# Will this change to a Trainium2 kernel pass its check?

The kernel runs 3 model parts in a row (gptneo, difft, gpt2xl) on the 8 cores of one Trainium2 chip. It is written with Tile and Bass and kept as a source tree under src/, which a build step joins into one file. The check builds it, runs it in the instruction-level simulator with the race detector on, and compares the outputs with a reference. The source before the change passes.

## The change

~~~diff
--- a/src/schedule.py
+++ b/src/schedule.py
@@ -60,18 +60,21 @@
             steps.insert(4, (own_in.load, 0))
             steps.insert(8, (own_in.load, 1))
             steps.insert(11, (exchange.attn_fold, 0))
+            steps.append((exchange.attn_centre, 0))
         if t == 4:
             steps = [
-                (qkv.queries, 4), (exchange.attn_centre, 0), (qkv.keys, 4), (exchange.attn_norm, 0, False), (attn.scores, 3), (qkv.values, 4), (attn.weights, 3), (attn.mix, 3), (oproj.tile, 3)
+                (qkv.queries, 4), (exchange.attn_norm, 0, False), (qkv.keys, 4), (attn.scores, 3), (qkv.values, 4), (attn.weights, 3), (attn.mix, 3),
+                (oproj.tile, 3),
             ]
         n = go(k, at, n, *steps)
     return n
 def feed(k, at, n):
     up, down = (lambda g, j: (ffn.up, g, j)), (lambda g, u: (ffn.down, g, u))
     n = go(
-        k, at, n, (attn.scores, 4), up(0, 0), (attn.weights, 4), (attn.mix, 4), (exchange.attn_fold, 1), (oproj.tile, 4),
-        (load, lambda k, end: dplan.attention_loads(k, end) + xplan.qkv_loads(k, end), ("o", 4)), (exchange.attn_centre, 1), up(0, 1), (exchange.attn_norm, 1, True),
-        up(0, 2), (exchange.attn_fold, 2), up(0, 3), (exchange.attn_centre, 2), up(1, 0), (exchange.attn_norm, 2, True), *(up(1, j) for j in range(1, 4)), *(up(2, j) for j in range(4)),
+        k, at, n, (attn.scores, 4), up(0, 0), (attn.weights, 4), (exchange.attn_fold, 1), (attn.mix, 4), (exchange.attn_centre, 1), (oproj.tile, 4),
+        (load, lambda k, end: dplan.attention_loads(k, end) + xplan.qkv_loads(k, end), ("o", 4)), (exchange.attn_norm, 1, True), up(0, 1), up(0, 2),
+        (exchange.attn_fold, 2), up(0, 3), (exchange.attn_centre, 2), up(1, 0), (exchange.attn_norm, 2, True),
+        *(up(1, j) for j in range(1, 4)), *(up(2, j) for j in range(4)),
         (load, dplan.gate_loads, ("up", 2)),
     )
     q, kk = 0, 1
@@ -87,7 +90,8 @@
     up, down = (lambda g, c: (dffn.up, g, c)), (lambda g, u: (dffn.down, g, u))
     n = go(
         k, at, n, (dqkv.heads, 1, q), (dqkv.heads, 1, kk), (dqkv.turn, 1, q), (dqkv.values, 1), (neo_out.last,), (dex.attn_fold, 0), (dqkv.turn, 1, kk),
-        (dqkv.heads, 2, q), (rows.prepare, 0, k.m.y0T[:], E["d3"]), (dattn.scores, 1), (dex.attn_norm, 0, False), (rows.publish, 0, k.m.y0T[:]), (dattn.weights, 1), (dattn.turn, 1),
+        (dqkv.heads, 2, q), (rows.prepare, 0, k.m.y0T[:], E["d3"]), (dattn.scores, 1), (dex.attn_norm, 0, False), (rows.publish, 0, k.m.y0T[:]),
+        (dattn.weights, 1), (dattn.turn, 1),
         (dqkv.heads, 2, kk), (dattn.scores, 2), (dattn.mix, 1), (dqkv.turn, 2, q), (dqkv.values, 2), (load, xplan.first_keys, ("dv", 2)),
         (dattn.weights, 2), (dattn.out, 1), (doproj.tile, 1), (dattn.turn, 2), (dqkv.turn, 2, kk), (dattn.mix, 2), up(0, 0), (dattn.out, 2),
         (doproj.tile, 2), up(0, 1), (own.fetch,), (dattn.scores, 3), up(0, 2), up(0, 3), (dattn.weights, 3), (dattn.turn, 3), down(0, 0),
@@ -96,8 +100,8 @@
     )
     return go(
         k, at, n, up(1, 0), (dex.attn_fold, 2), (xenter.norm, True), up(1, 1), (dex.attn_norm, 2, False), (xenter.pick,), (xqkv.project,),
-        (load, xplan.value_load, ("xq",)), up(1, 2), *((xkeys.turn, u) for u in range(6, 9)), up(1, 3), *((xkeys.turn, u) for u in range(9, 12)),
-        (own.fetch,), (xattn.scores,), (xattn.softmax,), (load, xplan.up_load), down(1, 0), down(1, 1), down(1, 2), (xattn.mix,), (load, xplan.down_loads),
+        (load, xplan.value_load, ("xq",)), *((xkeys.turn, u) for u in range(6, 12)), (own.fetch,), (xattn.scores,), (xattn.softmax,),
+        (load, xplan.up_load), up(1, 2), up(1, 3), (xattn.mix,), (load, xplan.down_loads), down(1, 0), down(1, 1), down(1, 2),
         (xblocks.oproj,), *(down(1, u) for u in range(3, 6)), (xex.attn_out,), up(2, 0), (rows.arrived, 0), (dex.fold_out, 1), up(2, 1), up(2, 2),
         (rows.prepare, 1, k.m.y1T[:, :, :48], E["e1"]), (rows.publish, 1, k.m.y1T[:, :, :48]), up(2, 3), (xblocks.up,), *(down(2, u) for u in range(3)),
         (rows.arrived, 1),
~~~

## Review

The change reorders step lists in src/schedule.py: attn_fold, attn_centre and attn_norm of the gptneo exchange, and the up, down and xkeys.turn steps around xattn. Nothing else has been printed yet. What does the file's unchanged step order look like, and what do go and load do with each step?

~~~text
$ cat -n src/schedule.py | sed -n '1,80p'
1	from src import layout, sections
2	from src.common import consts, own, rows, stream
3	from src.common.ctx import G
4	from src.difft import attn as dattn
5	from src.difft import exchange as dex
6	from src.difft import ffn as dffn
7	from src.difft import oproj as doproj
8	from src.difft import plan as dplan
9	from src.difft import prep as dprep
10	from src.difft import qkv as dqkv
11	from src.gpt2xl import attn as xattn
12	from src.gpt2xl import blocks as xblocks
13	from src.gpt2xl import enter as xenter
14	from src.gpt2xl import exchange as xex
15	from src.gpt2xl import keys as xkeys
16	from src.gpt2xl import plan as xplan
17	from src.gpt2xl import qkv as xqkv
18	from src.gptneo import attn, exchange, ffn, norm_in, oproj, own_in, plan, qkv
19	from src.gptneo import config as neo
20	from src.gptneo import out as neo_out
21	from src.loads import J
22	from src.order import E
23	def run(k):
24	    layout.take(k)
25	    with sections.section(k):
26	        at = {}
27	        n = front(k, at)
28	        n = feed(k, at, n)
29	        n = difft(k, at, n)
30	        gpt2xl(k, at, n)
31	        sections.finish(k)
32	    sections.store(k)
33	def go(k, at, n, *steps):
34	    for step, *args in steps:
35	        after = step(k, at, n, *args)
36	        n = n if after is None else after
37	    return n
38	def load(k, at, n, make, *slots):
39	    stream.issue(k, J, make(k, *([(k.s.gfull[at[j] % G], at[j] // G + 1)] for j in slots)))
40	def front(k, at):
41	    first, rest = plan.loads(k, consts.loads(k))
42	    stream.issue(k, J, first)
43	    k.pid = k.sp.partition_id()
44	    stream.issue(k, J, rest(dplan.small(k) + xplan.small(k)))
45	    k.act.preload_act_table_set(own.TABLE)
46	    consts.fill(k)
47	    n = go(k, at, 0, (norm_in.stats, 0))
48	    consts.build(k)
49	    n = go(k, at, n, (norm_in.scale, 0), (norm_in.turn, 0, 0), (norm_in.turn, 0, 1))
50	    for t in range(neo.T):
51	        steps = [
52	            (norm_in.stats, t + 1), (qkv.queries, t), (attn.scores, t - 1), (norm_in.scale, t + 1), (qkv.keys, t), (norm_in.turn, t + 1, 0),
53	            (attn.weights, t - 1), (qkv.values, t), (attn.mix, t - 1), (norm_in.turn, t + 1, 1), (oproj.tile, t - 1),
54	        ]
55	        steps = [s for s in steps if 0 <= s[1] < neo.T]
56	        if t == 2:
57	            steps += [(consts.vectors, i) for i in range(5)]
58	        if t == 3:
59	            steps.insert(2, (consts.settle,))
60	            steps.insert(4, (own_in.load, 0))
61	            steps.insert(8, (own_in.load, 1))
62	            steps.insert(11, (exchange.attn_fold, 0))
63	        if t == 4:
64	            steps = [
65	                (qkv.queries, 4), (exchange.attn_centre, 0), (qkv.keys, 4), (exchange.attn_norm, 0, False), (attn.scores, 3), (qkv.values, 4), (attn.weights, 3), (attn.mix, 3), (oproj.tile, 3)
66	            ]
67	        n = go(k, at, n, *steps)
68	    return n
69	def feed(k, at, n):
70	    up, down = (lambda g, j: (ffn.up, g, j)), (lambda g, u: (ffn.down, g, u))
71	    n = go(
72	        k, at, n, (attn.scores, 4), up(0, 0), (attn.weights, 4), (attn.mix, 4), (exchange.attn_fold, 1), (oproj.tile, 4),
73	        (load, lambda k, end: dplan.attention_loads(k, end) + xplan.qkv_loads(k, end), ("o", 4)), (exchange.attn_centre, 1), up(0, 1), (exchange.attn_norm, 1, True),
74	        up(0, 2), (exchange.attn_fold, 2), up(0, 3), (exchange.attn_centre, 2), up(1, 0), (exchange.attn_norm, 2, True), *(up(1, j) for j in range(1, 4)), *(up(2, j) for j in range(4)),
75	        (load, dplan.gate_loads, ("up", 2)),
76	    )
77	    q, kk = 0, 1
78	    return go(
79	        k, at, n, (own.fetch,), (dprep.cut,), *(down(0, u) for u in range(4)), (dprep.tables,), *(down(1, u) for u in range(5)), (dex.enter_fold, 0), down(1, 5),
80	        (dex.enter_norm, 0, False), down(1, 6), down(1, 7), *(down(2, u) for u in range(4)), (dqkv.heads, 0, q), (dqkv.heads, 0, kk),
~~~

The step order was shown up to line 80: go runs steps in listed order, while load takes a semaphore count from at[j] of a named slot. The exchange steps attn_fold, attn_centre and attn_norm of src/gptneo/exchange are moved by the change. Which engines, tiles and semaphores does each of them use, according to the source file of that module?

~~~text
$ cat -n src/gptneo/exchange.py | sed -n '1,80p'
1	from src.common import exchange, own, rows
2	from src.common.ctx import ALU
3	from src.gptneo.config import A, B_DOWN, B_M, C, D, G_M, GROUPS
4	from src.order import E, Q
5	def tokens(tiles):
6	    return slice(tiles[0] * A, (tiles[-1] + 1) * A)
7	def send(k, tiles, x, n, rx):
8	    rows.complete(k.pool, k, n)
9	    src, read = exchange.buffer(k, x)
10	    t0, nt = tiles[0], len(tiles)
11	    exchange.scatter_rows(k, src[:, :nt, :], k.m.recv[:, t0 : t0 + nt, :], rx, read, A)
12	def attn_fold(k, at, n, g):
13	    m, s = k.m, k.s
14	    e, q = E[f"o{g}"], Q[f"o{g}"]
15	    x = m.res[:, :, tokens(GROUPS[g])]
16	    if e == 0:
17	        k.pe.wait_ge(s.res, 2)
18	        k.dve.wait_ge(s.res, 2)
19	    ps = own.fold(k, e, (getattr(s, f"a2a_o{g}"), exchange.SENDERS), [m.recv[:, t, :] for t in GROUPS[g]], m.sel16, D, C, A)
20	    own.add(k, e, x, ps, x)
21	    own.sums(k, e, q, x, 128, C, mean=True)
22	def attn_centre(k, at, n, g):
23	    own.centred(k, E[f"o{g}"], Q[f"o{g}"], k.m.res[:, :, tokens(GROUPS[g])], 128, C, D)
24	def attn_norm(k, at, n, g, load):
25	    m, s = k.m, k.s
26	    e, q = E[f"o{g}"], Q[f"o{g}"]
27	    x = m.res[:, :, tokens(GROUPS[g])]
28	    w = x.shape[2]
29	    own.rstd(k, e, q, w, 128, D, True, load)
30	    h, sent = own.buffer(k, q)
31	    own.apply(k, e, q, h[:, : C * w].rearrange("p (c t) -> p c t", c=C), 128, C, m.vc1[:, G_M : G_M + C], m.vc1[:, B_M : B_M + C])
32	    bias = m.vc1[:, B_DOWN : B_DOWN + C].unsqueeze(2).to_broadcast([128, C, w])
33	    k.dve.tensor_tensor(out=x, in0=x, in1=bias, op=ALU.add).then_inc(s.res, 1)
34	    k.pool.wait_ge(s.ex_v, own.DVE * (e + 1))
35	    exchange.gather(k, h[:, : C * w], hT(k, g).rearrange("p r c t -> p r (c t)"), getattr(s, f"ag_h{g}"), sent)
36	def hT(k, g):
37	    return (k.m.hT0, k.m.hT1, k.m.hT2)[g][:]
~~~

The module calls own.fold, own.add, own.sums, own.centred, own.rstd and own.apply, with counts taken from the E and Q tables of src/order.py. Hazards to settle: shared PSUM bank of own, order-derived counts, res aliasing. How does src/common/own.py order these?

~~~text
$ cat -n src/common/own.py | sed -n '1,80p'
1	from src.common.chunks import chunk
2	from src.common.ctx import ACT, ALU, AX
3	PE, DVE, NORM = 3, 10, 3
4	TABLE = "natural_log_exp_and_others"
5	def fetch(k, at, n):
6	    k.act.preload_act_table_set(TABLE)
7	def buffer(k, q):
8	    h, sent = ((k.m.hown0, k.s.txh0), (k.m.hown1, k.s.txh1))[q % 2]
9	    if q >= 2:
10	        k.dve.wait_ge(sent, 16 * (q // 2))
11	    return h, sent
12	def fold(k, e, rx, parts, sel, width, chunks, a, alone=False):
13	    p = width // chunks
14	    pe, s = k.pe, k.s
15	    pe.wait_ge(*rx)
16	    if e:
17	        pe.wait_ge(s.ex_v, DVE * e - 3)
18	    n = len(parts)
19	    out = k.bank[7][:p, : chunks * n * a].rearrange("p (c t) -> p c t", c=chunks)
20	    for t, rows in enumerate(parts):
21	        for c in range(chunks):
22	            last = pe.matmul(out[:, c, t * a : t * a + a], chunk(rows, width, c), sel, start=True, stop=True)
23	    last.then_inc(s.ex_pe, PE if alone else 1)
24	    return out
25	def add(k, e, out, psum, res, alone=False):
26	    k.dve.wait_ge(k.s.ex_pe, PE * e + 1)
27	    k.dve.tensor_tensor(out=out, in0=res, in1=psum, op=ALU.add).then_inc(k.s.ex_v, DVE if alone else 1)
28	def shaped(t, p, chunks, n):
29	    return t[:p, : chunks * n].rearrange("p (c t) -> p c t", c=chunks)
30	def totals(k, count, p, lo, hi):
31	    k.pe.wait_ge(k.s.ex_v, count[1])
32	    k.pe.matmul(k.bank[7][:p, lo:hi], k.m.ones[:p, :p], k.m.ex_st[:p, lo:hi], start=True, stop=True).then_inc(k.s.ex_pe, count[0])
33	def sums(k, e, q, x, p, chunks, mean):
34	    s, act, dve, m = k.s, k.act, k.dve, k.m
35	    n = x.shape[2]
36	    src = x
37	    if not mean:
38	        src = shaped(m.ex_sq, p, chunks, n)
39	        act.wait_ge(s.ex_v, DVE * e + 1)
40	        act.activation(out=src, in_=x, func=ACT.Square).then_inc(s.ex_a, 1)
41	        dve.wait_ge(s.ex_a, NORM * q + 1)
42	    dve.wait_ge(s.ex_v, DVE * e + 1)
43	    dve.tensor_reduce(out=m.ex_st[:p, :n], in_=src.rearrange("p c t -> p t c"), axis=AX.X, op=ALU.add).then_inc(s.ex_v, 1)
44	def centred(k, e, q, x, p, chunks, width):
45	    s, act, dve, m = k.s, k.act, k.dve, k.m
46	    n = x.shape[2]
47	    ta, sq = shaped(m.ex_ta, p, chunks, n), shaped(m.ex_sq, p, chunks, n)
48	    totals(k, (1, DVE * e + 2), p, 0, n)
49	    dve.wait_ge(s.ex_pe, PE * e + 2)
50	    dve.tensor_scalar(out=m.ex_mm[:p, :n], in0=k.bank[7][:p, :n], scalar1=1.0 / width, scalar2=None, op0=ALU.mult).then_inc(s.ex_v, 1)
51	    dve.wait_ge(s.ex_v, DVE * e + 3)
52	    dve.tensor_tensor(out=ta, in0=x, in1=m.ex_mm[:p, :n].unsqueeze(1).to_broadcast([p, chunks, n]), op=ALU.subtract).then_inc(s.ex_v, 1)
53	    act.wait_ge(s.ex_v, DVE * e + 4)
54	    act.activation(out=sq, in_=ta, func=ACT.Square).then_inc(s.ex_a, 1)
55	    dve.wait_ge(s.ex_a, NORM * q + 1)
56	    dve.tensor_reduce(out=m.ex_st[:p, :n], in_=sq.rearrange("p c t -> p t c"), axis=AX.X, op=ALU.add).then_inc(s.ex_v, 1)
57	def rstd(k, e, q, n, p, width, mean, load):
58	    s, act, m = k.s, k.act, k.m
59	    totals(k, (1, DVE * e + 5) if mean else (2, DVE * e + 2), p, 0, n)
60	    if load:
61	        fetch(k, None, None)
62	    act.wait_ge(s.ex_pe, PE * e + 3)
63	    act.activation(out=m.ex_ln[:p, :n], in_=k.bank[7][:p, :n], func=ACT.Ln, scale=1.0 / width, bias=m.eps[:p, 0:1]).then_inc(s.ex_a, 1)
64	    act.wait_ge(s.ex_a, NORM * q + 2)
65	    act.activation(out=m.ex_rs[:p, :n], in_=m.ex_ln[:p, :n], func=ACT.Exp, scale=-0.5).then_inc(s.ex_a, 1)
66	def gained(k, e, x, p, chunks, gain):
67	    n = x.shape[2]
68	    ta = shaped(k.m.ex_ta, p, chunks, n)
69	    k.pool.wait_ge(k.s.ex_v, DVE * e + 1)
70	    k.pool.tensor_tensor(out=ta, in0=x, in1=gain.unsqueeze(2).to_broadcast([p, chunks, n]), op=ALU.mult).then_inc(k.s.ex_g, 1)
71	def apply(k, e, q, h, p, chunks, gain, bias):
72	    s, dve, m = k.s, k.dve, k.m
73	    n = h.shape[2]
74	    over_t = lambda ap: ap.unsqueeze(2).to_broadcast([p, chunks, n])
75	    ta, tb = shaped(m.ex_ta, p, chunks, n), shaped(m.ex_sq, p, chunks, n)
76	    dve.wait_ge(s.ex_a, NORM * q + 3)
77	    dve.tensor_tensor(out=tb, in0=ta, in1=m.ex_rs[:p, :n].unsqueeze(1).to_broadcast([p, chunks, n]), op=ALU.mult).then_inc(s.ex_v, 2)
78	    dve.wait_ge(s.ex_v, DVE * e + 7)
79	    dve.tensor_tensor(out=ta, in0=tb, in1=over_t(gain), op=ALU.mult).then_inc(s.ex_v, 1)
80	    dve.wait_ge(s.ex_v, DVE * e + 8)
~~~

The tables E and Q come from src/order.py, imported in line 4 of src/gptneo/exchange.py. Is the order of the exchange steps fixed there by hand, or is it derived from the step lists that the change edits?

~~~text
$ cat -n src/order.py | sed -n '1,60p'
1	ROWS = ("o0", "o1", "o2", "d0", "d1", "d2", "d3", "p0", "p1", "e0", "p2", "x0", "e1", "e2", "x1")
2	E = {name: i for i, name in enumerate(ROWS)}
3	Q = {name: i for i, name in enumerate(r for r in ROWS if r[0] != "e" and r not in ("d3", "x1"))}
~~~

The order table is fixed by hand, o0 e=0, o1 e=1, o2 e=2, and own.py uses one bank 7 and shared ex_ tiles with cumulative counts. Bank 7 is written by own.fold and own.totals. Bank 7 and the other PSUM banks could also be used by steps that the change now places between fold, centre and norm. Where are the banks used throughout src?

~~~text
$ grep -rnE 'bank\[|bank =|psum|\bG =|G, ' src
src/gptneo/own_in.py:13:    ps = k.bank[7][:].bitcast(BF16)[:, : 8 * T * A].rearrange("p (c t) -> p c t", c=8)
src/gptneo/norm_in.py:36:    bank = k.bank[b][:].bitcast(BF16)
src/gptneo/norm_in.py:39:        last = pe.transpose(bank[:, j * 128 : j * 128 + 128], m.xn[:].rearrange("t (p c) -> t c p", c=C)[:, c, :], m.identb[:])
src/gptneo/norm_in.py:48:        src, gain, bias = bank[:, j * 128 : j * 128 + 128], m.vc1[:, G_A + c : G_A + c + 1], m.vc1[:, B_A + c : B_A + c + 1]
src/gptneo/attn.py:15:        out = k.bank[4 + hh]
src/gptneo/attn.py:22:        dve.reduce_max(out=m.mx[:, hh : hh + 1], in_=k.bank[4 + hh][:, :w], axis=AX.X).then_inc(s.at_v, 1)
src/gptneo/attn.py:29:            out=m.p[:, hh, :w], in_=k.bank[4 + hh][:, :w], func=ACT.Exp, scale=SCALE, bias=m.nm[:, hh : hh + 1], accum_out=m.rs[:, hh : hh + 1]
src/gptneo/attn.py:41:    pT = k.bank[6][:].bitcast(BF16)
src/gptneo/attn.py:67:                k.bank[b][:, hh * 128 : hh * 128 + 128], m.v[:, first + j, hh * E : hh * E + E], m.pT[:, hh, j, :], start=j == 0, stop=j == nk - 1
src/gptneo/attn.py:74:    act.activation(out=out[:].rearrange("p h e -> p (h e)"), in_=k.bank[b][:, : H * 128], func=ACT.Copy).then_inc(s.gfree[b], 1)
src/gptneo/ffn.py:25:        out = k.bank[b][:, i * w : i * w + w].rearrange("p (r t) -> p r t", r=8)
src/gptneo/ffn.py:34:            in_=k.bank[b][:, i * w : i * w + w].rearrange("p (r t a) -> p r t a", r=8, t=nt),
src/gptneo/ffn.py:54:        last = pe.matmul(k.bank[b][:], hid[:, c, :], m.dn[:, c, cb * 512 : cb * 512 + 512], start=c == 0, stop=c == M - 1)
src/gptneo/qkv.py:11:        out = k.bank[n % G][:, (part * H + hh) * 128 : (part * H + hh + 1) * 128]
src/gptneo/qkv.py:29:    bank = k.bank[n % G]
src/gptneo/qkv.py:33:    act.activation(out=q[:].rearrange("p h e -> p (h e)"), in_=bank[:, : H * 128], func=ACT.Copy)
src/gptneo/qkv.py:35:        out=m.kT[:, :, t * 128 : t * 128 + 128], in_=bank[:, H * 128 :].rearrange("p (h e) -> p h e", h=H), func=ACT.Copy
src/gptneo/qkv.py:47:        last = pe.matmul(k.bank[b][:, : H * E], h[:, c, :], m.wv[:, c, :], start=c == 0, stop=c == C - 1)
src/gptneo/qkv.py:50:    dve.tensor_copy(out=m.v[:, t, :], in_=k.bank[b][:, : H * E]).then_inc(s.gfree[b], 1)
src/gptneo/oproj.py:21:            last = pe.matmul(k.bank[b][:], mix[:, hh, :], m.wo[:, hh, cb * 512 : cb * 512 + 512], start=hh == 0, stop=hh == H - 1)
src/common/ctx.py:9:G = 4
src/common/arena.py:15:    k.psum = k.nc.alloc_psum_tensor("psum", [128, 8 * 512], F32)
src/common/arena.py:16:    k.bank = [k.psum[:, b * 512 : b * 512 + 512] for b in range(8)]
src/common/arena.py:18:    return [t[:] for t in (*k.placed, k.psum)]
src/common/rows.py:10:    src = k.bank[b][: out.shape[0], :width]
src/common/rows.py:26:        bank = k.bank[b][:].bitcast(BF16)
src/common/rows.py:29:            last = pe.transpose(bank[:tok, j * p : j * p + p], yT[:, c0 + j, :], k.m.identb[:p, :p])
src/common/rows.py:36:        src = bank[:tok, : here * p].rearrange("t (c p) -> t p c", p=p)
src/common/consts.py:12:    t[:, MASK_D : MASK_D + 128] = np.where(j > i, NEG, 0)
src/common/consts.py:13:    t[:, MASK_F : MASK_F + 128] = np.where(j <= i, NEG, 0)
src/common/consts.py:77:    ps = k.bank[7][:].bitcast(BF16)[:width, :n]
src/common/own.py:19:    out = k.bank[7][:p, : chunks * n * a].rearrange("p (c t) -> p c t", c=chunks)
src/common/own.py:25:def add(k, e, out, psum, res, alone=False):
src/common/own.py:27:    k.dve.tensor_tensor(out=out, in0=res, in1=psum, op=ALU.add).then_inc(k.s.ex_v, DVE if alone else 1)
src/common/own.py:32:    k.pe.matmul(k.bank[7][:p, lo:hi], k.m.ones[:p, :p], k.m.ex_st[:p, lo:hi], start=True, stop=True).then_inc(k.s.ex_pe, count[0])
src/common/own.py:50:    dve.tensor_scalar(out=m.ex_mm[:p, :n], in0=k.bank[7][:p, :n], scalar1=1.0 / width, scalar2=None, op0=ALU.mult).then_inc(s.ex_v, 1)
src/common/own.py:63:    act.activation(out=m.ex_ln[:p, :n], in_=k.bank[7][:p, :n], func=ACT.Ln, scale=1.0 / width, bias=m.eps[:p, 0:1]).then_inc(s.ex_a, 1)
src/difft/attn.py:15:        out = k.bank[4 + hh]
src/difft/attn.py:20:        dve.reduce_max(out=st("mx")[:, hh : hh + 1], in_=k.bank[4 + hh][:, :w], axis=AX.X).then_inc(s.ds_v, 1)
src/difft/attn.py:28:            out=p[:, hh, :w], in_=k.bank[4 + hh][:, :w], func=ACT.Exp, scale=SCALE, bias=st("nm")[:, hh : hh + 1], accum_out=st("rs")[:, hh : hh + 1]
(86 lines in all)
~~~

The second half of the change moves xkeys.turn before up 1 2 and up 1 3, and moves down 1 0 to 1 2 behind xattn.mix. What slots, banks and semaphores does the step xkeys.turn use?

~~~text
$ cat -n src/gpt2xl/keys.py | sed -n '1,60p'
1	from src.common.ctx import BF16, G
2	from src.common.stream import landed
3	from src.gpt2xl.config import B
4	from src.loads import J
5	SLOTS = B * 2 // 8
6	def turn(k, at, n, u):
7	    at["keys", u] = n
8	    m, s, pe = k.m, k.s, k.pe
9	    if u % (SLOTS // 2) == 0:
10	        for half in range(2):
11	            landed(pe, k, J[f"x_k{u * 2 // SLOTS}{half}"])
12	    b = n % G
13	    pe.wait_ge(s.gfree[b], n // G)
14	    bank = k.bank[b][:].bitcast(BF16)
15	    for i in range(8):
16	        last = pe.transpose(bank[:, i * 128 : i * 128 + 128], m.x_k[:, u * 8 + i, :], m.identb[:])
17	    last.then_inc(s.gfull[b], 1)
18	    eng = k.dve if n % 2 else k.act
19	    copy = eng.tensor_copy if n % 2 else eng.copy
20	    eng.wait_ge(s.gfull[b], n // G + 1)
21	    copy(out=m.x_k[:, u * 8 : u * 8 + 8, :].rearrange("p i s -> p (i s)"), in_=bank[:]).then_inc(s.gfree[b], 1)
22	    return n + 1
~~~

The xattn steps scores, softmax and mix change their distance to the difft up and down steps. Which banks, slots and waits does the source of gpt2xl attn contain, and which fixed orders does it assume?

~~~text
$ cat -n src/gpt2xl/attn.py | sed -n '1,80p'
1	from src.common.ctx import ACT, ALU, AX, BF16, G
2	from src.common.stream import landed
3	from src.gpt2xl.config import B, E, H, HP
4	from src.gpt2xl.config import PAIRS as J2
5	from src.gpt2xl.config import SCALE
6	from src.gpt2xl.keys import SLOTS
7	from src.loads import J
8	def quadrants():
9	    return [(slice(64 * u + 32 * hp, 64 * u + 32 * hp + 32), u, hp) for u in range(2) for hp in range(HP)]
10	def scores(k, at, n):
11	    m, s, pe, act, dve = k.m, k.s, k.pe, k.act, k.dve
12	    dve.memset(m.ptd[:], 0.0).then_inc(s.xa_v, 1)
13	    pe.wait_ge(s.q_v, 6)
14	    for u in (at["keys", SLOTS - 2], at["keys", SLOTS - 1]):
15	        pe.wait_ge(s.gfree[u % G], u // G + 1)
16	    for i in range(4 * J2):
17	        out = k.bank[4 + i // 32][:, i % 32 * 16 : i % 32 * 16 + 16]
18	        last = pe.matmul(out, m.x_k[:, i, :], m.qd[:, i // 4 * 2 : i // 4 * 2 + 2, :, :], start=True, stop=True)
19	    last.then_inc(s.xa_pe, 1)
20	    all_ = k.psum[:, 4 * 512 : 7 * 512].rearrange("p (i u h r) -> p i u h r", u=2, h=H, r=2)
21	    kept = m.x_s[:].rearrange("p (i r) -> p i r", r=2)
22	    act.wait_ge(s.xa_pe, 1)
23	    for q, u, hp in quadrants():
24	        act.activation(out=kept[q], in_=all_[q, :, u, 2 * hp, :], func=ACT.Identity, scale=m.half[q, 0:1]).then_inc(s.xa_a, 1)
25	    for i, (q, u, hp) in enumerate(quadrants()):
26	        dve.wait_ge(s.xa_a, i + 1)
27	        last = dve.scalar_tensor_tensor(out=kept[q], in0=all_[q, :, u, 2 * hp + 1, :], scalar=m.half[q, 1:2], in1=kept[q], op0=ALU.mult, op1=ALU.add)
28	    last.then_inc(s.xa_v, 1)
29	    pe.wait_ge(s.xa_v, 2)
30	    rows = m.x_s[:].rearrange("p (j r) -> p r j", r=8)
31	    for r in range(8):
32	        pe.transpose(k.bank[4 + r // 4][:J2, r % 4 * 128 : r % 4 * 128 + 128], rows[:, r, :], m.ident[:])
33	    for u in range(2):
34	        for hp in range(HP):
35	            col = (u * HP + hp) * 2
36	            last = pe.matmul(k.bank[6][:J2, col : col + 2], m.kd[:, hp, u::2], m.hsel[:], start=True, stop=True)
37	    last.then_inc(s.xa_pe, 1)
38	def softmax(k, at, n):
39	    m, s, act, dve = k.m, k.s, k.act, k.dve
40	    W = 2 * H
41	    past = k.psum[:J2, 4 * 512 : 6 * 512].rearrange("j (r g t) -> j g r t", r=8, g=W)
42	    me = k.bank[6][:J2, :W]
43	    dve.wait_ge(s.xa_pe, 2)
44	    dve.tensor_reduce(out=m.x_mx[:], in_=past, axis=AX.XY, op=ALU.max).then_inc(s.xa_v, 1)
45	    dve.wait_ge(s.xa_v, 3)
46	    dve.tensor_tensor(out=m.x_m2[:], in0=m.x_mx[:], in1=me, op=ALU.max).then_inc(s.xa_v, 1)
47	    dve.wait_ge(s.xa_v, 4)
48	    dve.tensor_scalar(out=m.x_nm[:], in0=m.x_m2[:], scalar1=-SCALE, scalar2=None, op0=ALU.mult).then_inc(s.xa_v, 1)
49	    dve.wait_ge(s.xa_v, 5)
50	    dve.scalar_tensor_tensor(out=m.x_t[:], in0=me, scalar=SCALE, in1=m.x_nm[:], op0=ALU.mult, op1=ALU.add).then_inc(s.xa_v, 1)
51	    act.wait_ge(s.xa_v, 5)
52	    for g in range(W):
53	        last = act.activation(
54	            out=m.x_p[:, :, g, :], in_=past[:, g], func=ACT.Exp, scale=SCALE, bias=m.x_nm[:, g : g + 1], accum_out=m.x_r[:, g : g + 1]
55	        )
56	    last.then_inc(s.xa_a, 1)
57	    act.wait_ge(s.xa_v, 6)
58	    act.activation(out=m.x_es[:], in_=m.x_t[:], func=ACT.Exp).then_inc(s.xa_a, 1)
59	    dve.wait_ge(s.xa_a, 6)
60	    dve.tensor_tensor(out=m.x_den[:], in0=m.x_r[:], in1=m.x_es[:], op=ALU.add).then_inc(s.xa_v, 1)
61	    dve.wait_ge(s.xa_v, 7)
62	    dve.reciprocal(out=m.x_ri[:], in_=m.x_den[:]).then_inc(s.xa_v, 1)
63	    dve.wait_ge(s.xa_v, 8)
64	    ri = m.x_ri[:].unsqueeze(1).unsqueeze(3).to_broadcast([J2, 8, W, 16])
65	    dve.tensor_tensor(out=m.x_p[:], in0=m.x_p[:], in1=ri, op=ALU.mult).then_inc(s.xa_v, 1)
66	    dve.tensor_tensor(out=m.x_psf[:], in0=m.x_es[:], in1=m.x_ri[:], op=ALU.mult).then_inc(s.xa_v, 1)
67	    dve.wait_ge(s.xa_v, 10)
68	    dve.tensor_copy(out=m.x_psx[:], in_=m.x_psf[:].unsqueeze(2).to_broadcast([J2, W, E])).then_inc(s.xa_v, 1)
69	def mix(k, at, n):
70	    m, s, pe, act, dve = k.m, k.s, k.pe, k.act, k.dve
71	    pT = k.bank[6][:].bitcast(BF16)
72	    me = pT[:, 8 * J2 : 12 * J2].rearrange("p (g u j) -> p g j u", g=HP, u=2)
73	    pe.wait_ge(s.xa_v, 9)
74	    for r in range(8):
75	        pe.transpose(pT[:, r * J2 : r * J2 + J2], m.x_p[:, r].rearrange("j g t -> j (g t)"), m.identb[:J2, :J2])
76	    pe.wait_ge(s.xa_v, 11)
77	    for hp in range(HP):
78	        for u in range(2):
79	            col, g = (8 + hp * 2 + u) * J2, u * H + 2 * hp
80	            last = pe.transpose(pT[:, col : col + J2], m.x_psx[:, g : g + 2, :].rearrange("j g e -> j (g e)"), m.identb[:J2, :J2])
~~~

The difft steps up 1 2, up 1 3 and down 1 0 to 1 2 are moved around the xattn steps and around xplan.up_load and xplan.down_loads. Which slots, activation tiles and semaphores do they use in the source of difft ffn?

~~~text
$ cat -n src/difft/ffn.py | sed -n '1,80p'
1	from src.common import exchange, rows
2	from src.common.ctx import ACT, ALU, G
3	from src.common.stream import landed
4	from src.difft.config import A, C, GROUPS, M
5	from src.difft.exchange import hT, send
6	from src.loads import J
7	from src.order import E
8	def up(k, at, n, g, c2):
9	    at["gu", g, c2] = n
10	    m, s, pe, act, dve = k.m, k.s, k.pe, k.act, k.dve
11	    h = hT(k, g)
12	    nt = len(GROUPS[g])
13	    w = nt * 128
14	    b, sg = n % G, (m.sg0, m.sg1)[c2 % 2]
15	    if c2 == 0:
16	        pe.wait_ge(getattr(s, f"ag_f{g}"), 16)
17	        if g == 0:
18	            landed(pe, k, J["d_gate"])
19	            landed(pe, k, J["d_up"])
20	    pe.wait_ge(s.gfree[b], n // G)
21	    for i, weights in enumerate((m.d_gate, m.d_up)):
22	        out = k.bank[b][:, i * w : i * w + w].rearrange("p (r t) -> p r t", r=8)
23	        for c in range(C):
24	            last = pe.matmul(out, weights[:, c, c2 * 128 : c2 * 128 + 128], h[:, :, c, :], start=c == 0, stop=c == C - 1)
25	    last.then_inc(s.gfull[b], 1)
26	    act.wait_ge(s.gfull[b], n // G + 1)
27	    if c2 >= 2:
28	        sg_2 = at["gu", g, c2 - 2]
29	        act.wait_ge(s.gfree[sg_2 % G], sg_2 // G + 1)
30	    act.activation(out=sg[:, :w], in_=k.bank[b][:, :w], func=ACT.Silu).then_inc(s.sg_a, 1)
31	    dve.wait_ge(s.sg_a, M * g + c2 + 1)
32	    if c2 == 0:
33	        read = at["gd", g - 1] if g else at["dn", 3]
34	        dve.wait_ge(s.gfull[read % G], read // G + 1)
35	    dve.tensor_tensor(
36	        out=m.d_hid[:, c2, :nt, :].rearrange("p t (r a) -> p r t a", a=A), in0=sg[:, :w].rearrange("p (r t a) -> p r t a", r=8, a=A),
37	        in1=k.bank[b][:, w : 2 * w].rearrange("p (r t a) -> p r t a", r=8, a=A), op=ALU.mult,
38	    ).then_inc(s.gfree[b], 1)
39	    return n + 1
40	def down(k, at, n, g, u):
41	    m, s, pe = k.m, k.s, k.pe
42	    i, cb = u // 3, u % 3
43	    nup = at["gu", g, M - 1]
44	    part, after = exchange.buffer(k, E[f"e{g}"])[0], exchange.free(k, E[f"e{g}"])
45	    b = n % G
46	    if i == 0 and cb == 0:
47	        pe.wait_ge(s.gfree[nup % G], nup // G + 1)
48	        if g == 0:
49	            landed(pe, k, J["d_dn"])
50	    pe.wait_ge(s.gfree[b], n // G)
51	    for c in range(M):
52	        last = pe.matmul(k.bank[b][:], m.d_hid[:, c, i, :], m.d_dn[:, c, cb * 512 : cb * 512 + 512], start=c == 0, stop=c == M - 1)
53	    last.then_inc(s.gfull[b], 1)
54	    rows.evacuate(k, n, part[:, i, cb * 512 : cb * 512 + 512], 512, after)
55	    at["gd", g] = n
56	    if u == 3 * len(GROUPS[g]) - 1:
57	        send(k, g, E[f"e{g}"], n, getattr(s, f"a2a_e{g}"))
58	    return n + 1
~~~

The loads up_load and down_loads of xplan have a moved place among the up and down steps, while value_load still stands between up 1 1 and up 1 2. Into which memory do they load, and which semaphores do they wait on before overwriting it?

~~~text
$ cat -n src/gpt2xl/plan.py | sed -n '1,80p'
1	import numpy as np
2	from concourse import bass
3	from src.common import arena
4	from src.common.ctx import BF16, F32
5	from src.common.stream import Load
6	from src.gpt2xl.config import A, B, C, COLS, D, E, H, HID, HP, LAST, M, P, PAIRS, STEP, VECS4
7	def core_table():
8	    t = np.zeros((8, 128, 8), np.float32)
9	    for r in range(8):
10	        for i in range(A):
11	            t[r, 2 * (A * r + i) + 1, i] = 1
12	        t[r, :, A] = r == 7
13	    return t.reshape(8 * 128, 8)
14	def matrices(k, keys, qkv, out):
15	    arena.row(k, keys, ("x_k", [128, PAIRS * 4, 128], BF16))
16	    arena.row(k, qkv, ("x_wq", [P, C, COLS], BF16), ("x_wk", [P, C, COLS], BF16), ("x_wv", [P, C, COLS], BF16))
17	    arena.row(k, qkv, ("x_v", [128, PAIRS * 4, 128], BF16))
18	    arena.row(k, keys, ("x_up", [P, C, HID], BF16))
19	    arena.row(k, qkv, ("x_dn", [128, M, D], BF16))
20	    return arena.row(k, out, ("x_wo", [128, HP, D], BF16), ("yrow", [80, 2048], BF16))
21	def work(k, at):
22	    at = arena.row(k, at, ("xo", [16, 1536], BF16))
23	    return arena.row(
24	        k, at,
25	        ("x_ta", [128, 8, B], F32), ("x3n", [128, D], BF16), ("x_h", [P, C, B], BF16), ("x_bn", [128, 4, 6], F32), ("x_mv", [128, 2], F32),
26	        ("x_ln", [128, 1], F32), ("x_rs", [128, 1], F32), ("x_own", [P, C, A], F32), ("x_qkv", [128, 6, B], F32),
27	        ("qd", [128, B, H, 2], BF16), ("kd", [128, HP, B], F32), ("x_s", [128, PAIRS * 8], F32), ("x_x", [128, H, B], BF16),
28	        *((f"x_{v}", [PAIRS, 2 * H], F32) for v in ("mx", "m2", "nm", "r", "t", "es", "den", "ri", "psf")), ("x_tv", [128, HP, B], F32), ("x_mix", [128, HP, B], BF16), ("x_h2", [P, 8, C, A], BF16),
29	        ("x_pre", [128, M, B], F32), ("x_hid", [128, M, B], BF16), ("y2T", [P, C, A], BF16),
30	    )
31	def weights(k, first, second):
32	    arena.row(k, first, ("ptd", [128, PAIRS, 4, 2, 2, H], BF16))
33	    arena.row(k, second, ("x_p", [PAIRS, 8, 2 * H, 16], BF16), ("x_psx", [PAIRS, 2 * H, E], BF16))
34	def small(k):
35	    i, m = k.ins, k.m
36	    vec = lambda v: i["gpt2xl_" + v]
37	    own = lambda v: vec(v)[bass.ds(k.pid * STEP, COLS)].rearrange("(c p) -> c p", p=128)
38	    return [
39	        Load("x_core", m.x_core[:], k.nc.inline_tensor(core_table(), name="core_table")[bass.ds(k.pid * 128, 128), :]),
40	        *(Load("x_" + v, m.vb3[:, j * C : j * C + C], vec(v).rearrange("(p c) -> p c", c=C)) for j, v in enumerate(("g_a", "b_a", "b_o", "g_m", "b_m", "b_down"))),
41	        *(Load("x_" + v, m.vrow4[2 * j : 2 * j + 2, :], own(v)) for j, v in enumerate(("b_q", "b_k", "b_v"))),
42	        Load("x_b_up", m.vrow4[6:VECS4, :], vec("b_up")[: HID - LAST].rearrange("(c p) -> c p", p=128)),
43	        Load("x_b_last", m.vrow5[:], vec("b_up")[HID - LAST :].rearrange("(c p) -> c p", c=1)),
44	    ]
45	def cache(k, name, as_, pairs, gate):
46	    lo, hi = pairs
47	    src = k.ins[f"gpt2xl_{name}_past"].rearrange("(j u) h s e -> u j h s e", u=2)
48	    dst = getattr(k.m, "x_" + name)[:, 4 * lo : 4 * hi, :].rearrange("p (j i) e -> p j (i e)", i=4)
49	    return [
50	        Load(f"{as_}{u}", dst[64 * u : 64 * u + 64], src[u][lo:hi, bass.ds(k.pid * 3, H), :, :].rearrange("j h (t r) e -> (h t) j (r e)", r=8), gate)
51	        for u in range(2)
52	    ]
53	def tall(name, dst, src, gate, long=False):
54	    return [Load(name, dst[:96], src[:96], gate, long), Load(name + "_4", dst[96:], src[96:], gate, long)]
55	def rows(k, name):
56	    return k.ins["gpt2xl_w_" + name].rearrange("(p c) n -> p c n", c=C)
57	def qkv_loads(k, gate):
58	    return [ld for n in "qkv" for ld in tall("x_w" + n, getattr(k.m, "x_w" + n)[:], rows(k, n)[:, :, bass.ds(k.pid * STEP, COLS)], gate)]
59	def out_load(k, gate):
60	    return [Load("x_wo", k.m.x_wo[:], k.ins["gpt2xl_w_o"][bass.ds(k.pid * STEP, COLS), :].rearrange("(c p) n -> p c n", p=128), gate)]
61	def first_keys(k, gate):
62	    return cache(k, "k", "x_k0", (0, PAIRS // 2), gate)
63	def other_keys(k, gate):
64	    return cache(k, "k", "x_k1", (PAIRS // 2, PAIRS), [*gate, (k.s.ag_x, 16)])
65	def value_load(k, gate):
66	    return cache(k, "v", "x_v", (0, PAIRS), gate)
67	def up_load(k):
68	    return tall("x_up", k.m.x_up[:], rows(k, "up"), [(k.s.xa_pe, 1)], True)
69	def down_loads(k):
70	    gate = [(k.s.xa_pe, 4)]
71	    down = k.ins["gpt2xl_w_down"]
72	    return [
73	        Load("x_dn", k.m.x_dn[:, : M - 1, :], down[: HID - LAST, :].rearrange("(c p) n -> p c n", p=128), gate),
74	        Load("x_dl", k.m.x_dn[:LAST, M - 1, :], down[HID - LAST :, :], gate),
75	    ]
~~~

The listings so far show slot waits counted from n, and that dve.memset of ptd (src/gpt2xl/attn.py line 12) opens xattn.scores with no wait. Hazards to settle: whether up 1 2 and up 1 3 now use memory under ptd or x_p late; memory under ex_ tiles. Where does src/layout.py place these?

~~~text
$ cat -n src/layout.py | sed -n '1,80p'
1	from src.common import arena, consts, sems
2	from src.common.ctx import BF16, F32
3	from src.difft import config as dif
4	from src.difft import plan as dplan
5	from src.gpt2xl import config as xl
6	from src.gpt2xl import plan as xplan
7	from src.gptneo import config as neo
8	from src.gptneo import plan as nplan
9	def take(k):
10	    sems.take(k)
11	    place(k)
12	    arena.banks(k)
13	    consts.views(k)
14	def place(k):
15	    k.base = (k.nc.sbuf_usable_end - k.nc.sbuf_bytes_remaining + 31) // 32 * 32
16	    part = arena.row(
17	        k, 0,
18	        ("cb", [128, consts.COLS], BF16), ("ident", [128, 128], F32), ("hsel", [128, 2], F32), ("half", [128, 2], F32), ("ones", [128, 128], F32), ("eps", [128, 1], F32),
19	        ("vc1", [128, neo.VECS], F32), ("vc2", [128, dif.VECS], F32), ("vc3", [xl.P, xl.VECS], F32), ("vc4", [128, xl.VECS4], F32), ("vc5", [xl.LAST, 1], F32),
20	        ("lamc", [dif.E, 4], F32), ("lamp", [dif.E, 2], F32), ("lame", [128, 2], F32), ("cutv", [128, 2], F32),
21	        ("x_core", [128, 8], F32), ("selown", [128, xl.A], BF16), ("x3", [128, xl.D], BF16),
22	        ("ex_sq", [128, 512], F32), ("ex_ta", [128, 512], F32), ("ex_st", [128, 32], F32), ("ex_mm", [128, 32], F32),
23	        ("ex_ln", [128, 32], F32), ("ex_rs", [128, 32], F32), ("hown0", [128, 512], BF16), ("hown1", [128, 512], BF16),
24	        ("res", [128, neo.C, neo.T * neo.A], F32), ("y0T", [128, neo.C, neo.T * neo.A], BF16),
25	    )
26	    recv = arena.row(k, part, ("part0", [128, 2, 2048], BF16), ("part1", [128, 2, 2048], BF16))
27	    arena.row(k, part, ("cst", [128, consts.COLS], F32))
28	    arena.row(
29	        k, recv + 16384,
30	        ("vb1", [128, neo.B_UP], BF16), ("vrow1", [neo.M, 128], BF16), ("vb2", [128, dif.VECS], BF16), ("lamr", [4, dif.E], BF16), ("vb3", [xl.P, xl.VECS], BF16), ("vrow4", [xl.VECS4, 128], BF16), ("vrow5", [1, xl.LAST], BF16),
31	    )
32	    gather = arena.row(k, recv, ("recv", [128, 5, 2048], BF16))
33	    arena.row(k, recv + 1024, ("d_recv", [128, 5, dif.D], BF16))
34	    arena.row(k, recv + 16384, ("x_recv", [xl.B, xl.D], BF16))
35	    front = arena.row(
36	        k, gather, ("hT0", [128, 8, 16, 32], BF16), ("hT1", [128, 8, 16, 32], BF16), ("hT2", [128, 8, 16, 16], BF16), ("hid0", [128, 8, 2, 128], BF16)
37	    )
38	    arena.row(k, gather + 12288, ("xrow", [80, 2048], BF16))
39	    arena.row(k, gather + 4096, ("d_h0", [128, 8, 12, 16], BF16))
40	    xplan.weights(k, gather + 4096, gather + 8192)
41	    arena.row(k, gather + 8192, ("d_h1", [128, 8, 12, 32], BF16))
42	    arena.row(k, gather + 16384, ("d_h2", [128, 8, 12, 16], BF16))
43	    arena.row(k, front - 4096, ("d_hid", [128, 4, 2, 128], BF16))
44	    up = nplan.front(k, front)
45	    qkv = dplan.attention(k, front)
46	    out = qkv + 24576
47	    down, end = nplan.ffn(k, up, up + 32768, out)
48	    dplan.extra(k, out + 6144)
49	    ends = [dplan.gates(k, up) - down, dplan.work(k, down) - end, xplan.matrices(k, front, qkv, out) - up, xplan.work(k, down + 12800) - end]
50	    print("layout", end, k.nc.sbuf_usable_end - k.base - end, ends)
51	    assert max(ends) <= 0
~~~

In src/layout.py, x_p starts at gather + 8192 (line 40) and d_h1 also at gather + 8192 (line 41): shared bytes. Whether up 1 2 and up 1 3 read d_h1 depends on hT of src/difft/exchange.py. Does hT of group 1 return d_h1?

~~~text
$ cat -n src/difft/exchange.py | sed -n '1,60p'
1	from src.common import exchange, own, rows
2	from src.difft.config import A, C, D, G_A, G_M, GROUPS
3	from src.gptneo import out as neo_out
4	from src.order import E, Q
5	def tokens(g):
6	    return slice((GROUPS[g][0] + 1) * A, (GROUPS[g][-1] + 2) * A)
7	def hT(k, g):
8	    return (k.m.d_h0, k.m.d_h1, k.m.d_h2)[g][:]
9	def recv(k, g):
10	    return [k.m.d_recv[:, i + 1, :] for i in GROUPS[g]]
11	def send(k, g, x, n, rx):
12	    rows.complete(k.pool, k, n)
13	    src, read = exchange.buffer(k, x)
14	    t0, nt = GROUPS[g][0] + 1, len(GROUPS[g])
15	    exchange.scatter_rows(k, src[:, :nt, :D], k.m.d_recv[:, t0 : t0 + nt, :], rx, read, A)
16	def sums(k, name, x, gain):
17	    own.gained(k, E[name], x, 128, C, k.m.vc2[:, gain : gain + C])
18	    own.sums(k, E[name], Q[name], x, 128, C, mean=False)
19	def normed(k, g, name, w, rx, load):
20	    e, q = E[name], Q[name]
21	    own.rstd(k, e, q, w, 128, D, False, load)
22	    h, sent = own.buffer(k, q)
23	    own.scaled(k, e, q, q - Q["d0"] + 1, h[:, : C * w].rearrange("p (c t) -> p c t", c=C), 128, C)
24	    k.pool.wait_ge(k.s.ex_v, own.DVE * (e + 1))
25	    exchange.gather(k, h[:, : C * w], hT(k, g).rearrange("p r c t -> p r (c t)"), rx, sent)
26	def enter_fold(k, at, n, g):
27	    neo_out.fold(k, g)
28	    sums(k, f"d{g}", k.m.y0T[:, :C, tokens(g)], G_A)
29	def enter_norm(k, at, n, g, load):
30	    normed(k, g, f"d{g}", A * len(GROUPS[g]), getattr(k.s, f"ag_i{g}"), load)
31	def attn_fold(k, at, n, g):
32	    m, s = k.m, k.s
33	    e, tok = E[f"p{g}"], tokens(g)
34	    x = m.res[:, :C, tok]
35	    ps = own.fold(k, e, (getattr(s, f"a2a_p{g}"), exchange.SENDERS), recv(k, g), m.sel16, D, C, A)
36	    own.add(k, e, x, ps, m.y0T[:, :C, tok])
37	    sums(k, f"p{g}", x, G_M)
38	def attn_norm(k, at, n, g, load):
39	    normed(k, g, f"p{g}", A * len(GROUPS[g]), getattr(k.s, f"ag_f{g}"), load)
40	def fold_out(k, at, n, g):
41	    m, s = k.m, k.s
42	    e = E[f"e{g}"]
43	    t0, t1 = GROUPS[g][0] * A, (GROUPS[g][-1] + 1) * A
44	    ps = own.fold(k, e, (getattr(s, f"a2a_e{g}"), exchange.SENDERS), recv(k, g), m.sel16, D, C, A, alone=True)
45	    own.add(k, e, m.y1T[:, :, t0:t1], ps, m.res[:, :C, tokens(g)], alone=True)
~~~

Line 8 of src/difft/exchange.py returns d_h1 for group 1. The sizes of x_p ([PAIRS, 8, 2 * H, 16] in BF16) and of ptd depend on the constants of the gpt2xl config, and those of d_h1 on literals in layout. What are PAIRS, H, E and B there?

~~~text
$ grep -rnE = src/gpt2xl/config.py
2:B, D, P, C = 48, 1600, 100, 16
3:H, E, HP = 4, 64, 2
4:COLS, STEP = H * E, 3 * E
5:PAIRS = B // 2
6:HID, M = 800, 7
7:LAST = HID - 128 * (M - 1)
8:A = 6
9:SCALE = 0.125
10:BLOCK = 400
11:SHARDS = {"gpt2xl_w_up": (None, ALL), "gpt2xl_b_up": (ALL,), "gpt2xl_w_down": (ALL, None)}
12:G_A, B_A, B_O, G_M, B_M, B_DOWN, VECS = 0, 16, 32, 48, 64, 80, 96
13:B_QKV, B_UP, VECS4 = 0, 6, 12
~~~

PAIRS is 24, H is 4, so x_p fills gather + 8192 to 10240 inside d_h1. Does the changed kernel race at the bytes of d_h1 and x_p?

## Verdict

1. The change moves difft up 1 2 and up 1 3 from before xattn.scores to after xattn.softmax, and moves some gptneo centre, norm and fold steps earlier.
2. gptneo exchange: fold, centre, norm keep their order per group, and the ex_v, ex_pe and ex_a waits in own.py lines 15 to 80 use fixed counts. Bank 7 is apart from attention banks 4 to 6 and slots 0 to 3. The ex_ tiles and res lie in the first row of layout.py.
3. Slots: xkeys.turn 6 to 11 become consecutive (up 1 3 stood between 8 and 9 before), and gfree waits use n and at[], so the changed slot numbers stay consistent.
4. ptd fills gather + 4096 to 7168 (24*4*2*2*4*2 = 3072 bytes), clear of d_h1.
5. x_p starts at gather + 8192 with 8*8*16*2 = 2048 bytes on 24 partitions; d_h1 starts at the same byte (layout.py lines 40, 41). hT of group 1 is d_h1.
6. Before, PE read d_h1 in both ups ahead of scores; ACT's x_p write (src/gpt2xl/attn.py line 54) followed xa_pe 2 through DVE.
7. Now PE reads d_h1 after its xa_pe 2 increment, and first waits on xa_v 9 in mix (line 73). PE's gfree waits in both ups concern turns 8 and 9. Nothing orders ACT's and DVE's x_p writes with these reads: data race. A bad read or wrong values are the lesser alternatives.

Forecast: data race.

## The check

~~~text
tile_stack_gptneo_difft_gpt2xl.py: 41 modules, 1809 lines
E   concourse.bass_interp.WorkerRaceCondition: Worker process crashed during simulation: 1 (exit code 1), 2 (exit code 1), 3 (exit code 1), 4 (exit code 1), 5 (exit code 1), 6 (exit code 1), 7 (exit code 1), 8 (exit code 1)
E   Worker 1 raised bass_rust.RaceCondition: Single-core race (core 0)
E   WRITE(timed_kernel/x_p_142) without proper synchronization with prior op READ(timed_kernel/d_h1_144) which is PE instruction #2194, but this WRITE is only synchronized with PE instructions through #2181.
E   Prior Instruction I-4126 :  PE Matmult out=[dt.float32@psum_set+1280:[[4096, 128], [1, 256]]] in=[dt.bfloat16@timed_kernel/d_h1_144_set:[[3072, 128], [384, 8], [1, 32]], dt.bfloat16@timed_kernel/d_up_189_set+256:[[6144, 128], [1, 128]]] start_tensor_calc=True stop_tensor_calc=False tile_size=(128, 128) tile_position=(0, 0)  layer=timed_kernel
E   Current Instruction I-4088 : ACT Activation wait:S[xa_v]>=5 out=[dt.bfloat16@timed_kernel/x_p_142_set:[[1024, 24], [128, 8], [1, 16]], dt.float32@timed_kernel/x_r_244_set:[[8, 24], [1, 1]]] in=[dt.float32@psum_set+2048:[[4096, 24], [128, 8], [1, 16]], dt.float32@timed_kernel/x_nm_243_set:[[8, 24], [1, 1]], 0.125, 0] func=ActivationFunctionType.Exp  layer=timed_kernel
E   Prior READ AP: PhysicalAccessPattern(ap=[[3072, 128], [384, 8], [1, 32]], offset=0, dtype=dt.bfloat16, dynamic_ap_info=None, memref='timed_kernel/d_h1_144', memsetref='timed_kernel/d_h1_144_set', shape_register=None, bass_ap=None)
E   Current WRITE AP: PhysicalAccessPattern(ap=[[1024, 24], [128, 8], [1, 16]], offset=0, dtype=dt.bfloat16, dynamic_ap_info=None, memref='timed_kernel/x_p_142', memsetref='timed_kernel/x_p_142_set', shape_register=None, bass_ap=None)
E   Shadow view of prior READ:1219
E   Shadow view of current WRITE:2045
E   Prior Instruction Traceback:
E     File "test_sim_stack_gptneo_difft_gpt2xl.py", line 1161, in test_tile_stack_gptneo_difft_gpt2xl
E       _rtest()
E     File "test_sim_stack_gptneo_difft_gpt2xl.py", line 867, in test_tile_stack_gptneo_difft_gpt2xl
E       _ret = tile_stack_gptneo_difft_gpt2xl_kernel(tc, ins, outs)
E     File "src/main.py:9, in tile_stack_gptneo_difft_gpt2xl_kernel
E       schedule__run(common_ctx__Ctx(tc, ins, outs))
E     File "src/schedule.py:29, in schedule__run
E       n = schedule__difft(k, at, n)
E     File "src/schedule.py:101, in schedule__difft
E       return schedule__go(
E     File "src/schedule.py:35, in schedule__go
E       after = step(k, at, n, *args)
E     File "src/difft/ffn.py:24, in difft_ffn__up
E       last = pe.matmul(out, weights[:, c, c2 * 128 : c2 * 128 + 128], h[:, :, c, :], start=c == 0, stop=c == difft_config__C - 1)
E   Current Instruction Traceback:
E     File "test_sim_stack_gptneo_difft_gpt2xl.py", line 1161, in test_tile_stack_gptneo_difft_gpt2xl
E       _rtest()
E     File "test_sim_stack_gptneo_difft_gpt2xl.py", line 867, in test_tile_stack_gptneo_difft_gpt2xl
E       _ret = tile_stack_gptneo_difft_gpt2xl_kernel(tc, ins, outs)
E     File "src/main.py:9, in tile_stack_gptneo_difft_gpt2xl_kernel
E       schedule__run(common_ctx__Ctx(tc, ins, outs))
E     File "src/schedule.py:29, in schedule__run
E       n = schedule__difft(k, at, n)
E     File "src/schedule.py:101, in schedule__difft
E       return schedule__go(
E     File "src/schedule.py:35, in schedule__go
E       after = step(k, at, n, *args)
E     File "src/gpt2xl/attn.py:53, in gpt2xl_attn__softmax
E       last = act.activation(
E   caused by RuntimeError: in instruction I-4088: OpDebugInfo(OpDebugInfoData { op_name: None, tensorizer_id: None, filename: Some("tile_stack_gptneo_difft_gpt2xl.py"), lineno: Some(1139), bass_funcname: Some("gpt2xl_attn__softmax"), kernel_name: Some("test_tile_stack_gptneo_difft_gpt2xl:timed_kernel"), 
E   (The other workers' errors are in this exception's `raised`, and on stderr.)
1 failed
~~~

## Finding the cause

The run confirmed it: the ACT write of x_p met PE's read of d_h1 at the same bytes. Moving x_p and x_psx to the start of gather, where layout.py line 36 places hT0, would keep the new order. Does any other file than those already read place memory there?

~~~text
$ grep -rnE 'arena\.|alloc_sbuf|hT0|xplan\.weights' src
src/gptneo/plan.py:8:    return arena.row(
src/gptneo/plan.py:19:    arena.row(k, hidden, ("hid1", [128, M, 2, 128], BF16), ("hid2", [128, M, 1, 128], BF16))
src/gptneo/plan.py:20:    return arena.row(k, up, ("up", [128, C, M * 128], BF16)), arena.row(k, down, ("dn", [128, M, D], BF16))
src/gptneo/exchange.py:37:    return (k.m.hT0, k.m.hT1, k.m.hT2)[g][:]
src/sections.py:10:    done[s.fin, 4] = arena.everything(k)
src/common/arena.py:6:    t = k.nc.alloc_sbuf_tensor_at(name, list(shape), dtype, offset=k.base + offset)
src/difft/plan.py:6:    return arena.row(
src/difft/plan.py:13:    at = arena.row(k, at, ("d_gate", [128, C, M * 128], BF16), ("d_up", [128, C, M * 128], BF16))
src/difft/plan.py:14:    first = arena.row(
src/difft/plan.py:19:    last = arena.row(
src/difft/plan.py:24:    return arena.row(k, at, ("d_q_0", [E, H, 128], BF16), ("d_sq_0", [128, V], BF16))
src/difft/plan.py:26:    return arena.row(
src/layout.py:12:    arena.banks(k)
src/layout.py:16:    part = arena.row(
src/layout.py:26:    recv = arena.row(k, part, ("part0", [128, 2, 2048], BF16), ("part1", [128, 2, 2048], BF16))
src/layout.py:27:    arena.row(k, part, ("cst", [128, consts.COLS], F32))
src/layout.py:28:    arena.row(
src/layout.py:32:    gather = arena.row(k, recv, ("recv", [128, 5, 2048], BF16))
src/layout.py:33:    arena.row(k, recv + 1024, ("d_recv", [128, 5, dif.D], BF16))
src/layout.py:34:    arena.row(k, recv + 16384, ("x_recv", [xl.B, xl.D], BF16))
src/layout.py:35:    front = arena.row(
src/layout.py:36:        k, gather, ("hT0", [128, 8, 16, 32], BF16), ("hT1", [128, 8, 16, 32], BF16), ("hT2", [128, 8, 16, 16], BF16), ("hid0", [128, 8, 2, 128], BF16)
src/layout.py:38:    arena.row(k, gather + 12288, ("xrow", [80, 2048], BF16))
src/layout.py:39:    arena.row(k, gather + 4096, ("d_h0", [128, 8, 12, 16], BF16))
src/layout.py:40:    xplan.weights(k, gather + 4096, gather + 8192)
src/layout.py:41:    arena.row(k, gather + 8192, ("d_h1", [128, 8, 12, 32], BF16))
src/layout.py:42:    arena.row(k, gather + 16384, ("d_h2", [128, 8, 12, 16], BF16))
src/layout.py:43:    arena.row(k, front - 4096, ("d_hid", [128, 4, 2, 128], BF16))
src/gpt2xl/plan.py:15:    arena.row(k, keys, ("x_k", [128, PAIRS * 4, 128], BF16))
src/gpt2xl/plan.py:16:    arena.row(k, qkv, ("x_wq", [P, C, COLS], BF16), ("x_wk", [P, C, COLS], BF16), ("x_wv", [P, C, COLS], BF16))
src/gpt2xl/plan.py:17:    arena.row(k, qkv, ("x_v", [128, PAIRS * 4, 128], BF16))
src/gpt2xl/plan.py:18:    arena.row(k, keys, ("x_up", [P, C, HID], BF16))
src/gpt2xl/plan.py:19:    arena.row(k, qkv, ("x_dn", [128, M, D], BF16))
src/gpt2xl/plan.py:20:    return arena.row(k, out, ("x_wo", [128, HP, D], BF16), ("yrow", [80, 2048], BF16))
src/gpt2xl/plan.py:22:    at = arena.row(k, at, ("xo", [16, 1536], BF16))
src/gpt2xl/plan.py:23:    return arena.row(
src/gpt2xl/plan.py:32:    arena.row(k, first, ("ptd", [128, PAIRS, 4, 2, 2, H], BF16))
src/gpt2xl/plan.py:33:    arena.row(k, second, ("x_p", [PAIRS, 8, 2 * H, 16], BF16), ("x_psx", [PAIRS, 2 * H, E], BF16))
~~~

Rows at recv + 16384 share no bytes with x_p at gather if they end no later than gather. The vector rows vb1 to vrow5 lie there. Which readers in src/common/consts.py use them, and what sizes do their names give?

~~~text
$ cat -n src/common/consts.py | sed -n '1,80p'
1	import numpy as np
2	from concourse import mybir
3	from src.common.ctx import ALU, BF16, EPS
4	from src.common.stream import Load, landed
5	from src.loads import J
6	NEG = -1e30
7	IDENT, MASK_D, MASK_F, SEL16, ROT, SELX, SEL6, SUM, HSEL, HALF, COLS = 0, 128, 256, 384, 400, 496, 544, 552, 808, 810, 812
8	def table():
9	    t = np.zeros((128, COLS), np.float32)
10	    i, j = np.arange(128)[:, None], np.arange(128)[None, :]
11	    t[:, IDENT : IDENT + 128] = i == j
12	    t[:, MASK_D : MASK_D + 128] = np.where(j > i, NEG, 0)
13	    t[:, MASK_F : MASK_F + 128] = np.where(j <= i, NEG, 0)
14	    t[:, SEL16 : SEL16 + 16] = i % 16 == np.arange(16)[None, :]
15	    for f in range(48):
16	        t[48 + f, ROT + f], t[f, ROT + 48 + f] = -1, 1
17	        t[2 * f + 1, SELX + f] = 1
18	    t[:, SEL6 : SEL6 + 6] = i % 6 == np.arange(6)[None, :]
19	    for half in range(2):
20	        t[:, SUM + 128 * half : SUM + 128 * half + 128] = (i % 64 == j % 64) & (j // 64 == half)
21	        t[:, HSEL + half] = np.arange(128) // 64 == half
22	        t[:, HALF + half] = np.arange(128) % 32 // 16 == half
23	    return t
24	def loads(k):
25	    return [Load("cst", k.m.cst[:], k.nc.inline_tensor(table(), name="cst_table")[:, :])]
26	def views(k):
27	    m = k.m
28	    m.identb, m.maskd, m.maskf = (m.cb[:, c : c + 128] for c in (IDENT, MASK_D, MASK_F))
29	    m.sel16 = m.cb[:, SEL16 : SEL16 + 16]
30	    m.rot = m.cb[:96, ROT : ROT + 96]
31	    m.selx, m.sel6 = m.cb[:, SELX : SELX + 48], m.cb[:48, SEL6 : SEL6 + 6]
32	    m.sumsel = [m.cb[:, SUM + 128 * half : SUM + 128 * half + 128] for half in range(2)]
33	def fill(k):
34	    k.dve.memset(k.m.ones[:], 1.0)
35	    k.dve.memset(k.m.eps[:], EPS).then_inc(k.s.cst_v, 1)
36	    k.act.wait_ge(k.s.cst_v, 1)
37	def build(k):
38	    m, s, dve = k.m, k.s, k.dve
39	    landed(dve, k, J["cst"])
40	    dve.tensor_copy(out=m.ident[:], in_=m.cst[:, IDENT : IDENT + 128])
41	    dve.tensor_copy(out=m.hsel[:], in_=m.cst[:, HSEL : HSEL + 2])
42	    dve.tensor_copy(out=m.half[:], in_=m.cst[:, HALF : HALF + 2])
43	    dve.tensor_copy(out=m.cb[:], in_=m.cst[:]).then_inc(s.cst_v, 1)
44	    for eng in (k.pe, k.act, k.pool):
45	        eng.wait_ge(s.cst_v, 2)
46	    for v in ("g_a", "b_a"):
47	        landed(dve, k, J[v])
48	    dve.tensor_copy(out=m.vc1[:, :32], in_=m.vb1[:, :32]).then_inc(s.cst_v, 1)
49	    for eng in (k.act, dve):
50	        eng.wait_ge(s.cst_v, 3)
51	def vectors(k, at, n, i):
52	    m, dve = k.m, k.dve
53	    if i == 0:
54	        x = [J["x_" + v] for v in ("g_a", "b_a", "b_o", "g_m", "b_m", "b_down")]
55	        for j in (*(J[f"{v}{h}"] for v in ("b_o", "g_m", "b_m", "b_down") for h in range(2)), J["d_g_a"], J["d_g_m"], *x):
56	            landed(dve, k, j)
57	        dve.tensor_copy(out=m.vc1[:, 32:96], in_=m.vb1[:, 32:])
58	        dve.tensor_copy(out=m.vc2[:], in_=m.vb2[:])
59	        dve.tensor_copy(out=m.vc3[:], in_=m.vb3[:])
60	        return
61	    rows, names, out = (
62	        (m.vrow1, ("b_up",), m.vc1[:, 96:]), (m.lamr, ("lam",), m.lamc[:]), (m.vrow4, ("x_b_q", "x_b_k", "x_b_v", "x_b_up"), m.vc4[:]),
63	        (m.vrow5, ("x_b_last",), m.vc5[:]),
64	    )[i - 1]
65	    columns(k, i, rows[:], [J[v] for v in names], out)
66	def settle(k, at, n):
67	    landed(k.dve, k, J["x_core"])
68	    k.dve.tensor_copy(out=k.m.selown[:], in_=k.m.x_core[:, : k.m.selown.shape[1]]).then_inc(k.s.cst_v, 1)
69	    for eng in (k.pe, k.act, k.pool, k.dve):
70	        eng.wait_ge(k.s.cst_v, 8)
71	def columns(k, i, rows, loaded, out):
72	    n, width = rows.shape
73	    for j in loaded:
74	        landed(k.pe, k, j)
75	    if i > 1:
76	        k.pe.wait_ge(k.s.cst_v, 2 + i)
77	    ps = k.bank[7][:].bitcast(BF16)[:width, :n]
78	    k.pe.transpose(ps, rows, k.m.identb[:n, :n]).then_inc(k.s.cst_pe, 1)
79	    k.dve.wait_ge(k.s.cst_pe, i)
80	    k.dve.tensor_copy(out=out, in_=ps).then_inc(k.s.cst_v, 1)
~~~

A cure by location needs the sender side: remote writes that land at gather come from exchange.gather calls. Which lines in the whole of src send to another core's memory with a destination tile, so that all writers near gather are known?

~~~text
$ grep -rnE 'exchange\.(gather|scatter|gather_rows|scatter_rows)\(|remote_dma|einops' src
src/gptneo/exchange.py:11:    exchange.scatter_rows(k, src[:, :nt, :], k.m.recv[:, t0 : t0 + nt, :], rx, read, A)
src/gptneo/exchange.py:35:    exchange.gather(k, h[:, : C * w], hT(k, g).rearrange("p r c t -> p r (c t)"), getattr(s, f"ag_h{g}"), sent)
src/common/rows.py:49:    exchange.gather_rows(k, k.m.yrow[:tok, : chunks * p], k.rows[j][:, :, :], getattr(k.s, f"rx_y{j}"), k.s.txy)
src/common/exchange.py:8:    k.pool.remote_dma_broadcast_einops(dst, src, rx, read, rearrange=f"R (S a) {free} -> S (R a) {free}", sizes={"a": a, "S": 8})
src/common/exchange.py:10:    k.pool.remote_dma_broadcast_einops(dst, src, rx, read, repeat="R p f -> S p R f")
src/common/exchange.py:12:    k.pool.remote_dma_broadcast_einops(dst, src, rx, read, repeat="R p f -> S R p f")
src/difft/exchange.py:15:    exchange.scatter_rows(k, src[:, :nt, :D], k.m.d_recv[:, t0 : t0 + nt, :], rx, read, A)
src/difft/exchange.py:25:    exchange.gather(k, h[:, : C * w], hT(k, g).rearrange("p r c t -> p r (c t)"), rx, sent)
src/gpt2xl/enter.py:10:    k.pool.remote_dma_broadcast_einops(m.x3[:, :1536], m.xo[:], s.ag_x, s.txx, repeat="R p f -> S (R p) f")
src/gpt2xl/exchange.py:18:    exchange.gather(k, h[:P, : C * A], m.x_h2[:].rearrange("p r c t -> p r (c t)"), s.ag_g, sent)
src/gpt2xl/blocks.py:19:    exchange.scatter_rows(k, part, k.m.x_recv[:], rx, exchange.buffer(k, x)[1], A)
~~~

The greps showed arena.row lines in layout.py and plan files placing hT0 but no other listed tile at gather to gather + 4096, and no further remote destination there. The d_h0 tile starts at gather + 4096. Does the check pass with x_p and x_psx moved to gather, the new step order being kept?

The detector names the ACT write of x_p in softmax (src/gpt2xl/attn.py line 53) against a PE read of d_h1 in difft up (src/difft/ffn.py line 24). src/layout.py lines 40 and 41 start both tiles at gather + 8192. Before the change up 1 2 and up 1 3 stood before xattn.scores on PE, so xa_pe 2, DVE and xa_v 5 ordered their reads before the write. The change puts both ups after xattn.softmax in src/schedule.py: PE reads d_h1 after its xa_pe 2 increment, and the write waits for no later PE instruction. x_p (2048 bytes) and x_psx (1024 bytes) fit at gather to gather + 3072, below ptd and d_h0 at gather + 4096, on bytes of hT0, whose reads in the gptneo part precede the xattn steps on PE.

~~~diff
--- a/src/layout.py
+++ b/src/layout.py
@@ -37,7 +37,7 @@
     )
     arena.row(k, gather + 12288, ("xrow", [80, 2048], BF16))
     arena.row(k, gather + 4096, ("d_h0", [128, 8, 12, 16], BF16))
-    xplan.weights(k, gather + 4096, gather + 8192)
+    xplan.weights(k, gather + 4096, gather)
     arena.row(k, gather + 8192, ("d_h1", [128, 8, 12, 32], BF16))
     arena.row(k, gather + 16384, ("d_h2", [128, 8, 12, 16], BF16))
     arena.row(k, front - 4096, ("d_hid", [128, 4, 2, 128], BF16))
~~~

The check likely passes: x_p and x_psx no longer share bytes with d_h1, ptd stays where it was, and PE's hT0 reads lie before xa_pe 2, for which DVE waits before ACT and DVE write x_p and x_psx. The new step order is kept.

~~~text
tile_stack_gptneo_difft_gpt2xl.py: 41 modules, 1809 lines
Relative error of output 0 in the simulator: 4.185e-03
Relative error of output 1 in the simulator: 6.020e-03
Relative error of output 2 in the simulator: 7.295e-03
1 passed
~~~

## Why

In src/layout.py, x_p and d_h1 both started at gather + 8192. Before the change, difft up 1 2 and up 1 3 stood ahead of xattn.scores on PE, so softmax, which waits through DVE for xa_pe 2, wrote x_p after their d_h1 reads. The change placed both ups after xattn.softmax, where xa_pe 2 no longer covers those reads. The failing run raised RaceCondition for the ACT write of x_p against a PE read of d_h1. With x_p and x_psx moved to gather and the new order kept, the check passed; the runs do not show whether x_psx alone would have raced.

Here x_p on d_h1's bytes held with all group 1 ups ahead of xattn.scores and failed with two after xattn.softmax; that later order held once x_p and x_psx lay at gather.

Read before the verdict: src/schedule.py:1-80, src/gptneo/exchange.py:1-80, src/common/own.py:1-80, src/order.py:1-60, src/gpt2xl/keys.py:1-60, src/gpt2xl/attn.py:1-80, src/difft/ffn.py:1-80, src/gpt2xl/plan.py:1-80, src/layout.py:1-80, src/difft/exchange.py:1-60.
